# Will this change to a Trainium2 kernel pass its check?

The kernel runs 3 model parts in a row (whispd, granmoe, helium) on the 8 cores of one Trainium2 chip. It is written with Tile and Bass and kept as a source tree under src/, which a build step joins into one file. The check builds it, runs it in the instruction-level simulator with the race detector on, and compares the outputs with a reference. The source before the change passes.

## The change

~~~diff
--- a/src/schedule.py
+++ b/src/schedule.py
@@ -39,63 +39,67 @@
 def self_attention(k, index):
     t = k.t
     wait(k, k.pe, ("consts.pool", 1), ("consts.dve", 2))
+    warm.spin(k, 30, bank=3)
     norms.statistics(k, index)
     norms.normalize(k)
+    cross_kv.turned(k, 0, index)
+    cross_kv.lifted(k, 0)
     norms.first_gains(k)
     qkv.seed(k)
     biases.keys(k)
     norms.turn_in(k)
+    cross_kv.product_keys(k, 0, index)
+    cross_kv.keys_copied(k, 0)
+    cross_kv.product_values(k, 0, index)
+    cross_kv.values_copied(k, 0)
     qkv.queries(k, index)
     qkv.keys(k, index)
-    cross_kv.turned(k, 0, index)
-    cross_kv.lifted(k, 0)
+    qkv.values(k, index)
     self_attn.scores(k)
     self_attn.maxima(k)
     consts.below_keys(k, 0, 3)
-    qkv.values(k, index)
     self_attn.rows(k)
     biases.values(k)
     self_attn.shift(k)
-    cross_kv.product_keys(k, 0, index)
-    self_attn.mix(k)
-    cross_kv.keys_copied(k, 0)
     cross_kv.turned(k, 1, index)
     cross_kv.lifted(k, 1)
-    cross_kv.product_values(k, 0, index)
-    cross_kv.values_copied(k, 0)
+    self_attn.mix(k)
+    warm.spin(k, 8, bank=2)
     self_attn.turned(k)
     out_proj.gather(k, "heads", t.mix_t, t.mix_all, ("self.dve", 7))
     source_tiles(k, index)
     out_proj.project(k, "heads", index, "wo", 2, t.mix_all)
 def source_tiles(k, index):
-    for i in range(1, 5):
+    for i in range(1, 4):
         cross_kv.turned(k, i + 1, index)
         cross_kv.lifted(k, i + 1)
         cross_kv.product_keys(k, i, index)
         cross_kv.keys_copied(k, i)
         cross_kv.product_values(k, i, index)
         cross_kv.values_copied(k, i)
+        if i == 1:
+            consts.below_keys(k, 3, 7)
         if i == 2:
-            consts.below_keys(k, 3, 7)
             out_proj.seed_x(k, index)
-        if i == 3:
-            cross_kv.piece(k, 0)
-            consts.below_keys(k, 7, 12)
+    cross_kv.turned(k, 5, index)
+    cross_kv.lifted(k, 5)
+    cross_kv.piece(k, 0)
+    consts.below_keys(k, 7, 12)
     norms.other_gains(k)
 def cross_attention(k, index):
     t = k.t
+    cross_kv.product_keys(k, 4, index)
+    cross_kv.product_values(k, 4, index)
+    cross_q.seed(k)
+    norms.before_cross(k)
+    cross_kv.keys_copied(k, 4)
+    cross_kv.values_copied(k, 4)
     cross_kv.product_keys(k, 5, index)
+    cross_q.emit(k, index)
     cross_kv.product_values(k, 5, index)
-    cross_q.seed(k)
-    wait(k, k.pe, ("kv.vals", 5))
-    warm.spin(k, 6, bank=3)
-    norms.before_cross(k)
     cross_kv.keys_copied(k, 5)
     cross_kv.values_copied(k, 5)
     cross_kv.piece(k, 1)
-    cross_q.emit(k, index)
-    wait(k, k.pe, ("kv.keys", 10))
-    warm.spin(k, 8, bank=6)
     cross_attn.emit(k, lambda: out_proj.seed_bias(k))
     cross_attn.finish(k)
     out_proj.gather(k, "heads2", t.mix_t2, t.mix_all2, ("cross.mix_t", 1))
--- a/src/whispd/cross_kv.py
+++ b/src/whispd/cross_kv.py
@@ -9,7 +9,7 @@
 OWN = 6
 PIECES = ((0, 4), (4, 6))
 KEYS = (6, 5)
-VALUES = (3, 2, 3, 2, 3, 7)
+VALUES = (0, 2, 3, 2, 7, 7)
 def values(t, i):
     return t.values_c[:, i, 0 : HEADS * WIDE].rearrange("p (h e) -> p h e", h=HEADS)
 def turned(k, i, index):
@@ -34,7 +34,7 @@
     t, mem_t = k.t, k.t.mem_t[:, i % 2]
     if i == 0:
         need(k, k.pe, index, "wcv.0")
-    wait(k, k.pe, ("kv.vals", max(i - 1, 0)))
+    wait(k, k.pe, ("kv.vals", 5 if i == 5 else max(i - 1, 0)), ("kv.mem_t", 6 if i == 4 else i + 1))
     chain(k.pe, k.ps[VALUES[i]][:, 0:192], [(mem_t[:, c, :], t.wcv[:, c, :]) for c in range(6)], opens=True).then_inc(k.sem("kv.pv"), 1)
 def keys_copied(k, i):
     wait(k, k.dve, ("kv.pk", i + 1), ("bias.dve", 2))
--- a/src/whispd/loads.py
+++ b/src/whispd/loads.py
@@ -27,12 +27,12 @@
     mem = [Load(f"mem.{a}", k.t.mem[:, a:b, :], mem[:, a:b, :]) for a, b in ((0, 1), (1, 3), (3, 6))]
     return [
         Load("x", k.t.x[:], k.ins["whispd_x"].rearrange("(p r) d -> r p d", p=2)),
+        mem[0],
+        *_rows(k, "wck", "w_ck"),
+        *_rows(k, "wcv", "w_cv"),
         *_rows(k, "wq", "w_q"),
         *_rows(k, "wk", "w_k"),
         *_rows(k, "wv", "w_v"),
-        mem[0],
-        *_rows(k, "wck", "w_ck"),
-        *_rows(k, "wcv", "w_cv"),
         *mem[1:],
         *_rows(k, "wo", "w_o", 2),
         *_rows(k, "wcq", "w_cq"),
--- a/src/whispd/norms.py
+++ b/src/whispd/norms.py
@@ -28,6 +28,7 @@
     k.dve.wait_ge(k.sem("gains.dve"), 2)
     k.act.wait_ge(k.sem("gains.dve"), 2)
 def before_cross(k):
+    wait(k, k.pe, ("kv.vals", 4))
     prenorm.residual(k, "ln_c", residual(k, "heads"), _of(k, c.GAIN_C), _of(k, c.BIAS_C), 2, k.t.h_t[:, :, 0:96])
 def before_mlp(k):
     prenorm.residual(k, "ln_m", residual(k, "heads2"), _of(k, c.GAIN_M), _of(k, c.BIAS_M), 2, k.t.h_t[:, :, 0:96])
--- a/src/whispd/out_proj.py
+++ b/src/whispd/out_proj.py
@@ -7,7 +7,7 @@
 HALVES = ((0, 0, 512), (1, 512, 768))
 def seed_x(k, index):
     need(k, k.pe, index, "x")
-    wait(k, k.pe, ("vec.values", 48), ("bias.dve", 3))
+    wait(k, k.pe, ("vec.values", 48), ("bias.dve", 3), ("kv.vals", 1))
     x = k.t.x[:].rearrange("q p d -> q (p d)")
     for bank, lo, hi in HALVES:
         out = k.ps[bank][0:ROWS, 0 : hi - lo]
~~~

## Review

The diff reorders emission in src/schedule.py and changes VALUES and a wait in src/whispd/cross_kv.py. cross_kv.py sets the banks and semaphores of the source tiles. Which banks, tiles and semaphores does each step of a source tile read, write, wait on and increment?

~~~text
$ cat -n src/whispd/cross_kv.py | sed -n '1,75p'
1	from src.common import exchange
2	from src.common.matmul import chain
3	from src.common.order import wait
4	from src.common.stream import need
5	from src.common.transpose import turn
6	from src.whispd import biases
7	from src.whispd.config import E, HEADS, WIDE
8	from src.whispd.qkv import pair_and_third
9	OWN = 6
10	PIECES = ((0, 4), (4, 6))
11	KEYS = (6, 5)
12	VALUES = (3, 2, 3, 2, 3, 7)
13	def values(t, i):
14	    return t.values_c[:, i, 0 : HEADS * WIDE].rearrange("p (h e) -> p h e", h=HEADS)
15	def turned(k, i, index):
16	    t = k.t
17	    need(k, k.pe, index, f"mem.{(0, 1, 1, 3, 3, 3)[i]}")
18	    wait(k, k.pe, ("kv.mem_t", i))
19	    turn(k.pe, [(k.pb[7][:, c * 128 : c * 128 + 128], t.mem[:, i, c:768:6]) for c in range(6)], t.ident).then_inc(k.sem("kv.turned"), 1)
20	def lifted(k, i):
21	    t = k.t
22	    wait(k, k.act, ("kv.turned", i + 1), ("kv.pv", max(i - 1, 0)))
23	    k.act.copy(out=t.mem_t[:, i % 2], in_=k.pb[7][:, 0:768].rearrange("p (c r) -> p c r", c=6)).then_inc(k.sem("kv.mem_t"), 1)
24	def product_keys(k, i, index):
25	    t, ps, mem_t = k.t, k.ps[KEYS[i % 2]], k.t.mem_t[:, i % 2]
26	    if i == 0:
27	        need(k, k.pe, index, "wck.0")
28	        wait(k, k.pe, ("bias.dve", 2))
29	    wait(k, k.pe, ("kv.keys", max(2 * i - 2, 0)), ("kv.mem_t", i + 1))
30	    for n, (out, cols) in enumerate(pair_and_third(ps, 128)):
31	        last = chain(k.pe, out, [(t.wck[:, c, cols], mem_t[:, c, :]) for c in range(6)], opens=n == 0)
32	    last.then_inc(k.sem("kv.pk"), 1)
33	def product_values(k, i, index):
34	    t, mem_t = k.t, k.t.mem_t[:, i % 2]
35	    if i == 0:
36	        need(k, k.pe, index, "wcv.0")
37	    wait(k, k.pe, ("kv.vals", max(i - 1, 0)))
38	    chain(k.pe, k.ps[VALUES[i]][:, 0:192], [(mem_t[:, c, :], t.wcv[:, c, :]) for c in range(6)], opens=True).then_inc(k.sem("kv.pv"), 1)
39	def keys_copied(k, i):
40	    wait(k, k.dve, ("kv.pk", i + 1), ("bias.dve", 2))
41	    biases.keys_out(k, k.t.keys_c[0:E, i], k.ps[KEYS[i % 2]], 0, 128, k.sem("kv.keys"))
42	def values_copied(k, i):
43	    wait(k, k.act, ("kv.pv", i + 1))
44	    by_head = k.ps[VALUES[i]][:, 0:192].rearrange("r (h e) -> r h e", h=HEADS)
45	    k.act.copy(out=values(k.t, i)[:, :, 0:E], in_=by_head).then_inc(k.sem("kv.vals"), 1)
46	def piece(k, n):
47	    t, (lo, hi) = k.t, PIECES[n]
48	    wait(k, k.pool, ("kv.keys", 2 * hi), ("kv.vals", hi))
49	    flat = lambda ap: ap.rearrange("p i h e -> p (i h e)")
50	    exchange.across_halves(k, f"kv.in{n}", [
51	        (flat(t.keys_c[0:E, OWN + lo : OWN + hi]), flat(t.keys_c[0:E, lo:hi])),
52	        tuple(t.values_c[:, a + lo : a + hi].rearrange("p i w -> p (i w)") for a in (OWN, 0)),
53	    ])
~~~

The file shows that turned writes pb[7], lifted copies pb[7] to mem_t[i % 2] on act, and products of keys go to banks 6 and 5, of values to VALUES. With the diff, values use banks 0, 2, 3, 2, 7, 7. Since norms steps now stand between source-tile steps, what banks and waits do src/whispd/norms.py steps have?

~~~text
$ cat -n src/whispd/norms.py | sed -n '1,50p'
1	from src.common import prenorm
2	from src.common.order import wait
3	from src.common.stream import need
4	from src.whispd import config as c
5	from src.whispd.out_proj import residual
6	def _of(k, first):
7	    return k.t.gains[:, first : first + 6]
8	def _tiles(k):
9	    return [[(k.t.x[:, i, lo : lo + 384], lo, []) for lo in (0, 384)] for i in range(2)]
10	def statistics(k, index):
11	    need(k, k.dve, index, "x")
12	    prenorm.statistics(k, "ln_a", _tiles(k))
13	def normalize(k):
14	    prenorm.normalize(k, "ln_a", _tiles(k))
15	def first_gains(k):
16	    t = k.t
17	    k.dve.wait_ge(k.sem("vec.gain"), 32)
18	    k.dve.tensor_copy(out=t.gains[:, 0:12], in_=t.gains_in[:, 0:12]).then_inc(k.sem("gains.dve"), 1)
19	def turn_in(k):
20	    t = k.t
21	    k.dve.wait_ge(k.sem("gains.dve"), 1)
22	    k.act.wait_ge(k.sem("gains.dve"), 1)
23	    ready = [[("ln_a.dve", 8 + 2 * i), ("consts.pool", 1)] for i in range(2)]
24	    prenorm.transposed(k, "ln_a", 2, _of(k, c.GAIN_A), _of(k, c.BIAS_A), 2, t.h_t, ready)
25	def other_gains(k):
26	    wait(k, k.dve, ("vec.cross", 48), ("vec.mlp", 80))
27	    k.dve.tensor_copy(out=k.t.gains[:, 12:36], in_=k.t.gains_in[:, 12:36]).then_inc(k.sem("gains.dve"), 1)
28	    k.dve.wait_ge(k.sem("gains.dve"), 2)
29	    k.act.wait_ge(k.sem("gains.dve"), 2)
30	def before_cross(k):
31	    prenorm.residual(k, "ln_c", residual(k, "heads"), _of(k, c.GAIN_C), _of(k, c.BIAS_C), 2, k.t.h_t[:, :, 0:96])
32	def before_mlp(k):
33	    prenorm.residual(k, "ln_m", residual(k, "heads2"), _of(k, c.GAIN_M), _of(k, c.BIAS_M), 2, k.t.h_t[:, :, 0:96])
~~~

The changed VALUES puts tiles in banks 0 and 7, so the complete set of PSUM bank users matters. Which lines over the whole of src/ name a PSUM bank through ps, pb or a bank argument?

~~~text
$ grep -rnE '\b(ps|pb|pf)\[|bank' src
src/main.py:15:    slab, banks = arena.slab(nc)
src/main.py:16:    with slab, banks as psum:
src/schedule.py:91:    warm.spin(k, 6, bank=3)
src/schedule.py:98:    warm.spin(k, 8, bank=6)
src/schedule.py:103:    warm.spin(k, 36, bank=3)
src/schedule.py:110:    warm.spin(k, NORM, bank=3)
src/schedule.py:133:    warm.spin(k, 16, bank=3)
src/schedule.py:136:    warm.spin(k, 16, bank=4)
src/schedule.py:147:    warm.spin(k, 12, bank=7)
src/common/warm.py:1:def spin(k, count, bank=7):
src/common/warm.py:3:        k.pe.matmul(k.ps[bank][:, 0:128], lhsT=k.t.ident[:], rhs=k.t.ident[:], start=True, stop=True, skip_group_check=True)
src/common/arena.py:26:def banks(psum):
src/common/arena.py:34:        nc.psum_tensor("banks", [128, 8 * 512], F32),
src/common/context.py:9:        self.ps, self.pb = arena.banks(psum)
src/common/prenorm.py:27:def normalize_banks(k, name, tile):
src/common/prenorm.py:35:def transposed(k, name, m, gain, bias, bank, out, ready_at):
src/common/prenorm.py:40:            dst = k.pb[bank + part]
src/common/prenorm.py:46:        src = k.pb[bank][:, c * rows : (c + 1) * rows]
src/common/prenorm.py:50:        src = k.pb[bank + 1][:, (c - 3) * rows : (c - 2) * rows]
src/common/prenorm.py:52:def residual(k, name, tile, gain, bias, bank, out):
src/common/prenorm.py:54:    normalize_banks(k, name, tile)
src/common/prenorm.py:55:    transposed(k, name, 1, gain, bias, bank, out, [[(name + ".dve", 5), (name + ".act", 3)]])
src/whispd/cross_attn.py:15:    bank = k.ps[2 + n % RING]
src/whispd/cross_attn.py:22:    chain(k.pe, bank[0:ROWS, :].rearrange("q (i r) -> q i r", i=4), [(t.queries_c[:, h, :], t.keys_c[:, 4 * j : 4 * j + 4, h, :])], opens=True).then_inc(k.sem("cross.s"), 1)
src/whispd/cross_attn.py:25:    softmax.negated_max(k.dve, t.neg9[:, at : at + 1], bank[0:ROWS, :]).then_inc(k.sem("cross.max"), 1)
src/whispd/cross_attn.py:32:    src = k.ps[4][E : E + 1, h * 96 : h * 96 + 96]
src/whispd/cross_attn.py:36:    k.act.copy(out=k.t.queries_c[E : E + 1, h, :], in_=k.ps[4][E : E + 1, h * 96 : h * 96 + 96]).then_inc(k.sem("cross.row"), 1)
src/whispd/cross_attn.py:39:    bank = k.ps[SHIFTED[u % 2]]
src/whispd/cross_attn.py:43:        last = k.pe.matmul(bank[:, i * 96 : i * 96 + 96], lhsT=t.keys_c[:, 4 * j + i, h, :], rhs=t.queries_c[:, h, :], start=i == 0, stop=True, skip_group_check=True)
src/whispd/cross_attn.py:47:    softmax.weights(k.act, out, bank[:, 0:384].rearrange("r (i q) -> r i q", i=4), SCALE).then_inc(k.sem("cross.exp"), 1)
src/whispd/cross_attn.py:53:        last = chain(k.pe, k.ps[6][0:ROWS, h * WIDE : h * WIDE + WIDE], [(t.probs_c[:, h, i, :], values(t, i)[:, h, :])], opens=h == 0 and i == 0)
src/whispd/cross_attn.py:62:            warm.spin(k, 4, bank=6)
src/whispd/cross_attn.py:85:    mixed = k.ps[6][0:ROWS, 0 : HEADS * WIDE].rearrange("q (h e) -> q h e", h=HEADS)
src/whispd/cross_attn.py:88:    turn(k.pe, [(k.pb[2][0:32, j * 96 : j * 96 + 96], t.mixed[:, j:192:6]) for j in range(6)], t.ident).then_inc(k.sem("cross.turned"), 1)
src/whispd/cross_attn.py:90:    k.dve.tensor_copy(out=t.mix_t2[:], in_=k.pb[2][0:32, 0:576]).then_inc(k.sem("cross.mix_t"), 1)
src/whispd/cross_q.py:9:    for i, (out, cols) in enumerate(pair_and_third(k.ps[4], 96)):
src/whispd/cross_q.py:12:    t, ps = k.t, k.ps[4]
src/whispd/cross_q.py:21:    k.act.copy(out=t.queries_c[0:E, 0:3:2, :], in_=ps[0:E, 0:192].rearrange("e (h q) -> e h q", h=2)).then_inc(k.sem("cq.act"), 1)
src/whispd/cross_q.py:22:    k.act.copy(out=t.queries_c[0:E, 1, :], in_=ps[E : 2 * E, 0:96]).then_inc(k.sem("cq.act"), 1)
src/whispd/cross_kv.py:19:    turn(k.pe, [(k.pb[7][:, c * 128 : c * 128 + 128], t.mem[:, i, c:768:6]) for c in range(6)], t.ident).then_inc(k.sem("kv.turned"), 1)
(155 lines in all)
~~~

The norms lines show turn_in calling prenorm.transposed at bank 2 and before_cross calling prenorm.residual at bank 2; the grep shows bank + 1 is written too, and 155 matches exceed the printed list, so bank users are not complete. What orders the transposes, the act and dve reads and the normalization in src/common/prenorm.py?

~~~text
$ cat -n src/common/prenorm.py | sed -n '1,60p'
1	from src.common.kinds import ADD, FN, MUL, SUB
2	from src.common.order import wait
3	from src.common.transpose import turn
4	EPS = 1e-5
5	def statistics(k, name, tiles):
6	    t, d = k.t, k.sem(name + ".dve")
7	    for i, tile in enumerate(tiles):
8	        for j, (src, _, waits) in enumerate(tile):
9	            wait(k, k.dve, *waits)
10	            k.dve.bn_stats(out=t.ln_stats[:, i, j, :], in_=src).then_inc(d, 1)
11	        k.dve.wait_ge(d, 3 * i + 2)
12	        k.dve.bn_aggr(out=t.ln_mean[:, i, :], in_=t.ln_stats[:, i].rearrange("p a b -> p (a b)")).then_inc(d, 1)
13	        rstd(k, name, i)
14	def rstd(k, name, i):
15	    t, a = k.t, k.sem(name + ".act")
16	    wait(k, k.act, (name + ".dve", 3 * i + 3))
17	    k.act.activation(out=t.ln_rstd[:, i : i + 1], in_=t.ln_mean[:, i, 1:2], func=FN.Ln, bias=EPS).then_inc(a, 1)
18	    k.act.wait_ge(a, 2 * i + 1)
19	    k.act.activation(out=t.ln_rstd[:, i : i + 1], in_=t.ln_rstd[:, i : i + 1], func=FN.Exp, scale=-0.5).then_inc(a, 1)
20	def normalize(k, name, tiles):
21	    t, d = k.t, k.sem(name + ".dve")
22	    for i, tile in enumerate(tiles):
23	        k.dve.wait_ge(k.sem(name + ".act"), 2 * i + 2)
24	        for src, first, _ in tile:
25	            xn = t.xn[:, i, first : first + src.shape[-1]]
26	            k.dve.tensor_scalar(out=xn, in0=src, scalar1=t.ln_mean[:, i, 0:1], scalar2=t.ln_rstd[:, i : i + 1], op0=SUB, op1=MUL).then_inc(d, 1)
27	def normalize_banks(k, name, tile):
28	    t, d = k.t, k.sem(name + ".dve")
29	    (one, _, _), (two, first, _) = tile
30	    k.dve.wait_ge(k.sem(name + ".act"), 2)
31	    k.dve.scalar_tensor_tensor(out=t.ln_shift[:], in0=t.ln_mean[:, 0, 0:1], scalar=-1.0, in1=t.ln_rstd[:, 0:1], op0=MUL, op1=MUL).then_inc(d, 1)
32	    k.dve.tensor_scalar(out=t.xn[:, 0, 0:first], in0=one, scalar1=t.ln_mean[:, 0, 0:1], scalar2=t.ln_rstd[:, 0:1], op0=SUB, op1=MUL).then_inc(d, 1)
33	    wait(k, k.act, (name + ".dve", 4))
34	    k.act.activation(out=t.xn[:, 0, first:768], in_=two, func=FN.Identity, scale=t.ln_rstd[:, 0:1], bias=t.ln_shift[:, 0:1]).then_inc(k.sem(name + ".act"), 1)
35	def transposed(k, name, m, gain, bias, bank, out, ready_at):
36	    t, rows = k.t, 96 * m
37	    for i in range(m):
38	        wait(k, k.pe, *ready_at[i])
39	        for part in (0, 1):
40	            dst = k.pb[bank + part]
41	            last = turn(k.pe, [(dst[:, c * rows + i * 96 : c * rows + i * 96 + 96], t.xn[:, i, 3 * part + c : 768 : 6]) for c in range(3)], t.ident)
42	            if i == m - 1:
43	                last.then_inc(k.sem(name + ".pe"), 1)
44	    k.dve.wait_ge(k.sem(name + ".pe"), 1)
45	    for c in range(3):
46	        src = k.pb[bank][:, c * rows : (c + 1) * rows]
47	        k.dve.tensor_scalar(out=out[:, c, :], in0=src, scalar1=gain[:, c : c + 1], scalar2=bias[:, c : c + 1], op0=MUL, op1=ADD).then_inc(k.sem(name + ".lo"), 1)
48	    k.act.wait_ge(k.sem(name + ".pe"), 2)
49	    for c in range(3, 6):
50	        src = k.pb[bank + 1][:, (c - 3) * rows : (c - 2) * rows]
51	        k.act.activation(out=out[:, c, :], in_=src, func=FN.Identity, scale=gain[:, c : c + 1], bias=bias[:, c : c + 1]).then_inc(k.sem(name + ".hi"), 1)
52	def residual(k, name, tile, gain, bias, bank, out):
53	    statistics(k, name, [tile])
54	    normalize_banks(k, name, tile)
55	    transposed(k, name, 1, gain, bias, bank, out, [[(name + ".dve", 5), (name + ".act", 3)]])
56	ORDER = (0, 3, 1, 4, 2, 5)
57	def ready(k, engine, name, c):
58	    engine.wait_ge(k.sem(name + (".lo" if c < 3 else ".hi")), c % 3 + 1)
~~~

The diff moves steps inside src/schedule.py. What is the old order of self_attention, source_tiles and cross_attention, and what runs before and after them?

~~~text
$ cat -n src/schedule.py | sed -n '20,99p'
20	    settle(k)
21	def enter(k, every):
22	    stream.issue(k, every, 0, 1)
23	    vectors.fetch(k, k.sp, "gain", loads.group(k, "gain"))
24	    stream.issue(k, every, 1)
25	    tables.logs(k)
26	    k.locate()
27	    vectors.fetch(k, k.pool, "keys", loads.group(k, "keys"))
28	    consts.emit(k)
29	    vectors.fetch(k, k.pool, "values", loads.group(k, "values"))
30	    exchange.meet(k)
31	    for name in ("cross", "mlp"):
32	        vectors.fetch(k, k.pool, name, loads.group(k, name))
33	    vectors.fetch(k, k.pool, "granmoe", granmoe_loads.vectors(k))
34	    vectors.fetch(k, k.pool, "helium", helium_loads.vectors(k))
35	def whispd(k, index):
36	    self_attention(k, index)
37	    cross_attention(k, index)
38	    feed_forward(k, index)
39	def self_attention(k, index):
40	    t = k.t
41	    wait(k, k.pe, ("consts.pool", 1), ("consts.dve", 2))
42	    norms.statistics(k, index)
43	    norms.normalize(k)
44	    norms.first_gains(k)
45	    qkv.seed(k)
46	    biases.keys(k)
47	    norms.turn_in(k)
48	    qkv.queries(k, index)
49	    qkv.keys(k, index)
50	    cross_kv.turned(k, 0, index)
51	    cross_kv.lifted(k, 0)
52	    self_attn.scores(k)
53	    self_attn.maxima(k)
54	    consts.below_keys(k, 0, 3)
55	    qkv.values(k, index)
56	    self_attn.rows(k)
57	    biases.values(k)
58	    self_attn.shift(k)
59	    cross_kv.product_keys(k, 0, index)
60	    self_attn.mix(k)
61	    cross_kv.keys_copied(k, 0)
62	    cross_kv.turned(k, 1, index)
63	    cross_kv.lifted(k, 1)
64	    cross_kv.product_values(k, 0, index)
65	    cross_kv.values_copied(k, 0)
66	    self_attn.turned(k)
67	    out_proj.gather(k, "heads", t.mix_t, t.mix_all, ("self.dve", 7))
68	    source_tiles(k, index)
69	    out_proj.project(k, "heads", index, "wo", 2, t.mix_all)
70	def source_tiles(k, index):
71	    for i in range(1, 5):
72	        cross_kv.turned(k, i + 1, index)
73	        cross_kv.lifted(k, i + 1)
74	        cross_kv.product_keys(k, i, index)
75	        cross_kv.keys_copied(k, i)
76	        cross_kv.product_values(k, i, index)
77	        cross_kv.values_copied(k, i)
78	        if i == 2:
79	            consts.below_keys(k, 3, 7)
80	            out_proj.seed_x(k, index)
81	        if i == 3:
82	            cross_kv.piece(k, 0)
83	            consts.below_keys(k, 7, 12)
84	    norms.other_gains(k)
85	def cross_attention(k, index):
86	    t = k.t
87	    cross_kv.product_keys(k, 5, index)
88	    cross_kv.product_values(k, 5, index)
89	    cross_q.seed(k)
90	    wait(k, k.pe, ("kv.vals", 5))
91	    warm.spin(k, 6, bank=3)
92	    norms.before_cross(k)
93	    cross_kv.keys_copied(k, 5)
94	    cross_kv.values_copied(k, 5)
95	    cross_kv.piece(k, 1)
96	    cross_q.emit(k, index)
97	    wait(k, k.pe, ("kv.keys", 10))
98	    warm.spin(k, 8, bank=6)
99	    cross_attn.emit(k, lambda: out_proj.seed_bias(k))
~~~

Since product_values 0 moves to bank 0 and sits before qkv.queries and the self_attn steps, the self side matters. Which PSUM banks and semaphores do the lines of src/whispd/self_attn.py name?

~~~text
$ grep -rnE '^def |k?\.?ps\[|k\.pb\[|wait\(|then_inc|wait_ge|^[A-Z]+ =|need\(' src/whispd/self_attn.py
7:SHIFTED = (4, 2)
8:def scores(k):
11:    wait(k, pe, ("consts.pool", 3), ("consts.dve", 3), ("qkv.act", 2), ("qkv.dve", 2))
15:        chain(pe, ps[bank][0:ROWS, 0 : n * 192].rearrange("q (h r) -> q h r", h=n), [(ident, wide)], opens=True)
17:            last = chain(pe, ps[bank][0:ROWS, i * 192 : i * 192 + 192], [(t.queries[:, h, :], t.keys[:, h, :])])
18:        last.then_inc(k.sem("self.pe"), 1)
19:def maxima(k):
22:    k.dve.wait_ge(done, 1)
23:    softmax.negated_max(k.dve, t.neg[:, 0:2], ps[4][0:ROWS, 0:384].rearrange("q (h r) -> q h r", h=2)).then_inc(dve, 1)
24:    k.dve.wait_ge(done, 2)
25:    softmax.negated_max(k.dve, t.neg[:, 2:3], ps[2][0:ROWS, 0:192]).then_inc(dve, 1)
26:def rows(k):
29:    wait(k, pe, ("self.dve", 2))
31:        last = softmax.max_row(pe, ps[5][E : E + 1, h * 96 : h * 96 + 96], t.neg[:, h : h + 1], t.ident)
32:    last.then_inc(done, 1)
33:    k.act.wait_ge(done, 3)
34:    k.act.copy(out=t.queries[E : E + 1], in_=ps[5][E : E + 1, 0:288].rearrange("e (h q) -> e h q", h=3)).then_inc(k.sem("self.act"), 1)
35:def shift(k):
41:        chain(pe, ps[bank][0:ROWS, 0:288].rearrange("r (h q) -> r h q", h=3), [(t.ident[0:ROWS, 0:ROWS], hidden)], opens=True)
42:    wait(k, pe, ("self.act", 1))
45:            last = chain(pe, ps[bank][0:ROWS, h * 96 : h * 96 + 96], [(t.keys[:, h, j * 96 : j * 96 + 96], t.queries[:, h, :])])
46:        last.then_inc(done, 1)
47:        k.act.wait_ge(done, 4 + j)
48:        softmax.weights(k.act, t.probs[:, j, :], ps[bank][0:ROWS, 0:288], SCALE).then_inc(k.sem("self.act"), 1)
49:def mix(k):
52:    wait(k, pe, ("qkv.act", 3))
54:        wait(k, pe, ("self.act", 2 + j))
56:            last = chain(pe, ps[5][0:ROWS, h * WIDE : h * WIDE + WIDE], [(t.probs[:, j, h * 96 : h * 96 + 96], t.values[:, j, h, :])], opens=j == 0 and h == 0)
57:    last.then_inc(done, 1)
58:    wait(k, k.dve, ("self.pe", 6), ("bias.dve", 3))
59:    mixed = ps[5][0:ROWS, 0 : HEADS * WIDE].rearrange("q (h e) -> q h e", h=HEADS)
61:def turned(k):
63:    wait(k, k.pe, ("self.dve", 6))
64:    turn(k.pe, [(k.pb[4][0:32, j * 96 : j * 96 + 96], t.mixed[:, j:192:6]) for j in range(6)], t.ident).then_inc(done, 1)
65:    k.dve.wait_ge(done, 7)
66:    k.dve.tensor_copy(out=t.mix_t[:], in_=k.pb[4][0:32, 0:576]).then_inc(k.sem("self.dve"), 1)
~~~

The diff moves qkv.queries, keys and values relative to the source-tile products. Which banks do the steps of src/whispd/qkv.py write, and what do they wait for?

~~~text
$ cat -n src/whispd/qkv.py | sed -n '1,70p'
1	from src.common.kinds import ds
2	from src.common.matmul import chain, row
3	from src.common.order import wait
4	from src.common.prenorm import ORDER, ready
5	from src.common.stream import need
6	from src.whispd import biases
7	from src.whispd.config import B_Q, E, ROWS
8	def pair_and_third(bank, n):
9	    return ((bank[:, 0:n], slice(0, 2 * E)), (bank[0:E, n : 2 * n], slice(2 * E, 3 * E)))
10	def seed(k):
11	    wait(k, k.pe, ("vec.keys", 48))
12	    for i, (out, cols) in enumerate(pair_and_third(k.ps[4], ROWS)):
13	        row(k.pe, out, k.t.rows[0:1, B_Q + cols.start : B_Q + cols.stop], k.t.ones[0:1, 0:ROWS], opens=i == 0)
14	def queries(k, index):
15	    t, act, bank = k.t, k.sem("qkv.act"), k.ps[4]
16	    need(k, k.pe, index, "wq.0")
17	    mine = ds(k.at.pe_rows, ROWS)
18	    for out, cols in pair_and_third(bank, ROWS):
19	        for c in ORDER:
20	            if cols.start == 0:
21	                ready(k, k.pe, "ln_a", c)
22	            last = chain(k.pe, out, [(t.wq[:, c, cols], t.h_t[:, c, mine])])
23	    last.then_inc(k.sem("qkv.pe"), 1)
24	    k.act.wait_ge(k.sem("qkv.pe"), 1)
25	    k.act.copy(out=t.queries[0:E, 0:3:2, :], in_=bank[0:E, 0 : 2 * ROWS].rearrange("e (h q) -> e h q", h=2)).then_inc(act, 1)
26	    k.act.copy(out=t.queries[0:E, 1, :], in_=bank[E : 2 * E, 0:ROWS]).then_inc(act, 1)
27	def keys(k, index):
28	    t, pe = k.t, k.pe
29	    need(k, pe, index, "wk.0")
30	    for i, (out, cols) in enumerate(pair_and_third(k.ps[2], 2 * ROWS)):
31	        last = chain(pe, out, [(t.wk[:, c, cols], t.h_t[:, c, :]) for c in range(6)], opens=i == 0)
32	    last.then_inc(k.sem("qkv.pe"), 1)
33	    wait(k, k.dve, ("qkv.pe", 2), ("bias.dve", 2))
34	    biases.keys_out(k, t.keys[0:E], k.ps[2], 1, 2 * ROWS, k.sem("qkv.dve"))
35	def values(k, index):
36	    t, pe, bank = k.t, k.pe, k.ps[3]
37	    need(k, pe, index, "wv.0")
38	    for j in range(2):
39	        last = chain(pe, bank[0:ROWS, j * 192 : j * 192 + 192], [(t.h_t[:, c, j * 96 : j * 96 + 96], t.wv[:, c, :]) for c in range(6)], opens=j == 0)
40	    last.then_inc(k.sem("qkv.pe"), 1)
41	    k.act.wait_ge(k.sem("qkv.pe"), 3)
42	    k.act.copy(out=t.values[:, :, :, 0:E], in_=bank[0:ROWS, 0:384].rearrange("r (j h e) -> r j h e", j=2, h=3)).then_inc(k.sem("qkv.act"), 1)
~~~

self_attn lines 29-66 show mix awaiting self.act 3 before spin in bank 2, and prenorm 49-51 with norms 24 show act reading bank 3, clear of product_values 0 in bank 0. The diff drops the wait on kv.keys 10 before cross_attn.emit. Do src/whispd/cross_attn.py lines order banks 5, 6 and 7 after keys_copied 4, keys_copied 5 and values_copied 5?

~~~text
$ cat -n src/whispd/cross_attn.py | sed -n '1,80p'
1	from concourse import mybir
2	from src.common import exchange, softmax, warm
3	from src.common.kinds import FREE
4	from src.common.matmul import chain
5	from src.common.order import wait
6	from src.common.transpose import turn
7	from src.whispd.config import E, HEADS, ROWS, SCALE, TILES, WIDE
8	from src.whispd.cross_kv import values
9	ROUNDS = 3
10	ORDER = ((0, 0), (0, 1), (1, 0), (1, 1), (0, 2), (1, 2), (2, 0), (2, 1), (2, 2))
11	RING = 2
12	SHIFTED = (5, 7)
13	def scores(k, n):
14	    t, (h, j) = k.t, ORDER[n]
15	    bank = k.ps[2 + n % RING]
16	    if n < ORDER.index((0, j)) + 1:
17	        wait(k, k.pe, *(((("cq.act", 2), ("kv.keys", 8), ("consts.below", 12)), (("kv.keys", 12),), ())[j]))
18	        if j:
19	            exchange.landed(k, k.pe, f"kv.in{j - 1}", 2 * exchange.EACH)
20	    if n >= RING:
21	        wait(k, k.pe, ("cross.max", n - RING + 1))
22	    chain(k.pe, bank[0:ROWS, :].rearrange("q (i r) -> q i r", i=4), [(t.queries_c[:, h, :], t.keys_c[:, 4 * j : 4 * j + 4, h, :])], opens=True).then_inc(k.sem("cross.s"), 1)
23	    k.dve.wait_ge(k.sem("cross.s"), n + 1)
24	    at = ROUNDS * h + j
25	    softmax.negated_max(k.dve, t.neg9[:, at : at + 1], bank[0:ROWS, :]).then_inc(k.sem("cross.max"), 1)
26	    if j == ROUNDS - 1:
27	        k.dve.wait_ge(k.sem("cross.max"), n + 1)
28	        k.dve.tensor_reduce(out=t.neg[:, h : h + 1], in_=t.neg9[:, 3 * h : 3 * h + 3], axis=FREE, op=mybir.AluOpType.min).then_inc(k.sem("cross.min"), 1)
29	def max_row(k, h):
30	    t = k.t
31	    wait(k, k.pe, ("cross.min", h + 1), ("cross.row", h))
32	    src = k.ps[4][E : E + 1, h * 96 : h * 96 + 96]
33	    softmax.max_row(k.pe, src, t.neg[:, h : h + 1], t.ident).then_inc(k.sem("cross.r"), 1)
34	def row_copy(k, h):
35	    k.act.wait_ge(k.sem("cross.r"), h + 1)
36	    k.act.copy(out=k.t.queries_c[E : E + 1, h, :], in_=k.ps[4][E : E + 1, h * 96 : h * 96 + 96]).then_inc(k.sem("cross.row"), 1)
37	def shifted(k, h, j):
38	    t, u = k.t, ROUNDS * h + j
39	    bank = k.ps[SHIFTED[u % 2]]
40	    wait(k, k.pe, ("cross.exp", u - 1) if u >= 2 else ("kv.vals", 6))
41	    wait(k, k.pe, ("cross.row", h + 1))
42	    for i in range(4):
43	        last = k.pe.matmul(bank[:, i * 96 : i * 96 + 96], lhsT=t.keys_c[:, 4 * j + i, h, :], rhs=t.queries_c[:, h, :], start=i == 0, stop=True, skip_group_check=True)
44	    last.then_inc(k.sem("cross.st"), 1)
45	    k.act.wait_ge(k.sem("cross.st"), u + 1)
46	    out = t.probs_c[:, h, 4 * j : 4 * j + 4, :]
47	    softmax.weights(k.act, out, bank[:, 0:384].rearrange("r (i q) -> r i q", i=4), SCALE).then_inc(k.sem("cross.exp"), 1)
48	def mix(k, h):
49	    t = k.t
50	    for i in range(TILES):
51	        if i % 4 == 0:
52	            wait(k, k.pe, ("cross.exp", ROUNDS * h + i // 4 + 1))
53	        last = chain(k.pe, k.ps[6][0:ROWS, h * WIDE : h * WIDE + WIDE], [(t.probs_c[:, h, i, :], values(t, i)[:, h, :])], opens=h == 0 and i == 0)
54	    if h == HEADS - 1:
55	        last.then_inc(k.sem("cross.pv"), 1)
56	def emit(k, beside):
57	    for n in range(7):
58	        scores(k, n)
59	        if n == 1:
60	            beside()
61	        if 1 < n < 6:
62	            warm.spin(k, 4, bank=6)
63	    max_row(k, 0)
64	    row_copy(k, 0)
65	    shifted(k, 0, 0)
66	    scores(k, 7)
67	    max_row(k, 1)
68	    row_copy(k, 1)
69	    shifted(k, 0, 1)
70	    scores(k, 8)
71	    shifted(k, 0, 2)
72	    shifted(k, 1, 0)
73	    mix(k, 0)
74	    shifted(k, 1, 1)
75	    shifted(k, 1, 2)
76	    max_row(k, 2)
77	    row_copy(k, 2)
78	    mix(k, 1)
79	    for j in range(ROUNDS):
80	        shifted(k, 2, j)
~~~

The diff reorders the loads, and copies to keys_c, values_c and mem_t start earlier, so shared SBUF bytes are an open hazard. Which lines of src/ touch values_c, keys_c, mem_t, wck and wcv?

~~~text
$ grep -rnE 'values_c|keys_c|mem_t|wck|wcv|def need|xn\b.*=|"x"|below_keys|kv\.(vals|keys)' src
src/schedule.py:49:    qkv.keys(k, index)
src/schedule.py:54:    consts.below_keys(k, 0, 3)
src/schedule.py:61:    cross_kv.keys_copied(k, 0)
src/schedule.py:65:    cross_kv.values_copied(k, 0)
src/schedule.py:75:        cross_kv.keys_copied(k, i)
src/schedule.py:77:        cross_kv.values_copied(k, i)
src/schedule.py:79:            consts.below_keys(k, 3, 7)
src/schedule.py:83:            consts.below_keys(k, 7, 12)
src/schedule.py:90:    wait(k, k.pe, ("kv.vals", 5))
src/schedule.py:93:    cross_kv.keys_copied(k, 5)
src/schedule.py:94:    cross_kv.values_copied(k, 5)
src/schedule.py:97:    wait(k, k.pe, ("kv.keys", 10))
src/common/stream.py:19:def need(k, engine, index, name):
src/common/consts.py:15:    dve.memset(t.values_c[:, 0:6, 64:208], 1.0)
src/common/consts.py:25:def below_keys(k, lo, hi):
src/common/consts.py:26:    k.dve.memset(k.t.keys_c[64:128, lo:hi], 1.0).then_inc(k.sem("consts.below"), hi - lo)
src/common/prenorm.py:25:            xn = t.xn[:, i, first : first + src.shape[-1]]
src/common/prenorm.py:26:            k.dve.tensor_scalar(out=xn, in0=src, scalar1=t.ln_mean[:, i, 0:1], scalar2=t.ln_rstd[:, i : i + 1], op0=SUB, op1=MUL).then_inc(d, 1)
src/common/prenorm.py:32:    k.dve.tensor_scalar(out=t.xn[:, 0, 0:first], in0=one, scalar1=t.ln_mean[:, 0, 0:1], scalar2=t.ln_rstd[:, 0:1], op0=SUB, op1=MUL).then_inc(d, 1)
src/common/prenorm.py:34:    k.act.activation(out=t.xn[:, 0, first:768], in_=two, func=FN.Identity, scale=t.ln_rstd[:, 0:1], bias=t.ln_shift[:, 0:1]).then_inc(k.sem(name + ".act"), 1)
src/whispd/cross_attn.py:17:        wait(k, k.pe, *(((("cq.act", 2), ("kv.keys", 8), ("consts.below", 12)), (("kv.keys", 12),), ())[j]))
src/whispd/cross_attn.py:22:    chain(k.pe, bank[0:ROWS, :].rearrange("q (i r) -> q i r", i=4), [(t.queries_c[:, h, :], t.keys_c[:, 4 * j : 4 * j + 4, h, :])], opens=True).then_inc(k.sem("cross.s"), 1)
src/whispd/cross_attn.py:40:    wait(k, k.pe, ("cross.exp", u - 1) if u >= 2 else ("kv.vals", 6))
src/whispd/cross_attn.py:43:        last = k.pe.matmul(bank[:, i * 96 : i * 96 + 96], lhsT=t.keys_c[:, 4 * j + i, h, :], rhs=t.queries_c[:, h, :], start=i == 0, stop=True, skip_group_check=True)
src/whispd/cross_kv.py:14:    return t.values_c[:, i, 0 : HEADS * WIDE].rearrange("p (h e) -> p h e", h=HEADS)
src/whispd/cross_kv.py:18:    wait(k, k.pe, ("kv.mem_t", i))
src/whispd/cross_kv.py:23:    k.act.copy(out=t.mem_t[:, i % 2], in_=k.pb[7][:, 0:768].rearrange("p (c r) -> p c r", c=6)).then_inc(k.sem("kv.mem_t"), 1)
src/whispd/cross_kv.py:25:    t, ps, mem_t = k.t, k.ps[KEYS[i % 2]], k.t.mem_t[:, i % 2]
src/whispd/cross_kv.py:27:        need(k, k.pe, index, "wck.0")
src/whispd/cross_kv.py:29:    wait(k, k.pe, ("kv.keys", max(2 * i - 2, 0)), ("kv.mem_t", i + 1))
src/whispd/cross_kv.py:31:        last = chain(k.pe, out, [(t.wck[:, c, cols], mem_t[:, c, :]) for c in range(6)], opens=n == 0)
src/whispd/cross_kv.py:34:    t, mem_t = k.t, k.t.mem_t[:, i % 2]
src/whispd/cross_kv.py:36:        need(k, k.pe, index, "wcv.0")
src/whispd/cross_kv.py:37:    wait(k, k.pe, ("kv.vals", max(i - 1, 0)))
src/whispd/cross_kv.py:38:    chain(k.pe, k.ps[VALUES[i]][:, 0:192], [(mem_t[:, c, :], t.wcv[:, c, :]) for c in range(6)], opens=True).then_inc(k.sem("kv.pv"), 1)
src/whispd/cross_kv.py:39:def keys_copied(k, i):
src/whispd/cross_kv.py:41:    biases.keys_out(k, k.t.keys_c[0:E, i], k.ps[KEYS[i % 2]], 0, 128, k.sem("kv.keys"))
src/whispd/cross_kv.py:42:def values_copied(k, i):
src/whispd/cross_kv.py:45:    k.act.copy(out=values(k.t, i)[:, :, 0:E], in_=by_head).then_inc(k.sem("kv.vals"), 1)
src/whispd/cross_kv.py:48:    wait(k, k.pool, ("kv.keys", 2 * hi), ("kv.vals", hi))
(66 lines in all)
~~~

cross_attn lines 16-19 and 40 await kv.keys 12 and kv.vals 6 before banks 6, 5 and 7. The grep shows a dve memset on values_c at src/common/consts.py line 15, while values_copied 0 now precedes scores, whose waits include consts.dve 3. Which count does that memset raise, and on what does values_copied 0 depend?

~~~text
$ cat -n src/common/consts.py | sed -n '1,40p'
1	from src.common.kinds import ADD, FREE, GE, NE
2	from src.common.order import wait
3	HIDDEN = -float(2**100)
4	def emit(k):
5	    t, dve, pool, d = k.t, k.dve, k.pool, k.sem("consts.dve")
6	    dve.memset(t.ident[:], 0.0)
7	    dve.memset(t.mask[:, 0:192], 0.0)
8	    dve.memset(t.mask[:, 192:288], HIDDEN)
9	    dve.memset(t.mask_t[:, 0:2, :], 0.0)
10	    dve.memset(t.mask_t[:, 2, :], HIDDEN).then_inc(d, 1)
11	    dve.memset(t.ones_col[:], 1.0)
12	    dve.memset(t.quarter[:], 0.25)
13	    dve.memset(t.ones[:], 1.0).then_inc(d, 1)
14	    dve.memset(t.values[:, :, :, 64], 1.0)
15	    dve.memset(t.values_c[:, 0:6, 64:208], 1.0)
16	    for tensor, value in ((t.keys, 1.0), (t.queries, 0.0), (t.queries_c, 0.0)):
17	        last = dve.memset(tensor[64:128], value)
18	    last.then_inc(d, 1)
19	    wait(k, pool, ("consts.dve", 1))
20	    selects = ((t.ident[:], NE, 1, 128), (t.mask[:, 96:192], GE, 1, 96), (t.mask_t[:, 1, :], GE, -1, 96))
21	    for step, (out, op, sign, n) in enumerate(selects):
22	        wait(k, pool, ("consts.pool", step))
23	        fill = 1.0 if op == NE else HIDDEN
24	        pool.affine_select(out=out, in_=out, compare_op=op, fill=fill, base=0, pattern=[[-sign, n]], channel_multiplier=sign).then_inc(k.sem("consts.pool"), 1)
25	def below_keys(k, lo, hi):
26	    k.dve.memset(k.t.keys_c[64:128, lo:hi], 1.0).then_inc(k.sem("consts.below"), hi - lo)
27	def emit_folds(k):
28	    t, dve, d = k.t, k.dve, k.sem("consts.dve")
29	    with k.nc.allow_low_precision(reason="sums of one 1 and zeros"):
30	        for out, rows, n in ((t.fold24, 96, 24), (t.fold16, 128, 16), (t.fold3, 24, 3)):
31	            copies = t.ident[0:rows, 0:rows].rearrange("r (c i) -> r i c", i=n)
32	            dve.tensor_reduce(out=out[:], in_=copies, axis=FREE, op=ADD).then_inc(d, 1)
33	        dve.tensor_tensor(out=t.batch[:], in0=t.ident[0:64, 0:24], in1=t.ident[0:64, 32:56], op=ADD).then_inc(d, 1)
~~~

consts.py line 18 raises consts.dve to 3 after that memset; product_values 0 follows the bias.dve 2 wait of product_keys 0 on PE, likely later on dve than the memset. The loads order changed with wck and wcv ahead of wq. How does need in src/common/stream.py derive a count or queue from the load order?

~~~text
$ cat -n src/common/stream.py | sed -n '1,60p'
1	RING, TRICKLE = 8, 3
2	class Load:
3	    def __init__(self, name, dst, src, after=(), trickle=False):
4	        self.name, self.dst, self.src, self.after, self.trickle = name, dst, src, after, trickle
5	def slot(k, i):
6	    return k.sem(f"stream.{i % RING}")
7	def complete(k, engine, i):
8	    engine.wait_ge(slot(k, i), 16 * (i // RING + 1))
9	def issue(k, loads, first=0, end=None):
10	    for i, load in list(enumerate(loads))[first:end]:
11	        for name, count in load.after:
12	            k.sp.wait_ge(k.sem(name), count)
13	        ahead = i - (TRICKLE if load.trickle else RING)
14	        if ahead >= 0:
15	            complete(k, k.sp, ahead)
16	        if load.trickle and i >= RING:
17	            complete(k, k.sp, i - RING)
18	        k.sp.dma_start(out=load.dst, in_=load.src).then_inc(slot(k, i), 16)
19	def need(k, engine, index, name):
20	    complete(k, engine, index[name])
~~~

mem_t, keys_c and values_c are written earlier in the changed order, and wck and wcv are loaded earlier. Which lines over src/ place these tiles, and what shape or offset do they give beside wq, x, xn and h_t?

~~~text
$ grep -rnE '(^|[^.a-z_0-9])"?(mem|mem_t|keys_c|values_c|wck|wcv|wq|wk|wv|wo|xn|h_t|x)"?( ?[:=(] ?[^=]|", )|_rows\(|slab' src
src/main.py:15:    slab, banks = arena.slab(nc)
src/main.py:16:    with slab, banks as psum:
src/schedule.py:69:    out_proj.project(k, "heads", index, "wo", 2, t.mix_all)
src/common/arena.py:31:def slab(nc):
src/common/arena.py:33:        nc.sbuf_tensor("slab", [128, END - FIRST], mybir.dt.uint8),
src/common/prenorm.py:25:            xn = t.xn[:, i, first : first + src.shape[-1]]
src/whispd/cross_kv.py:25:    t, ps, mem_t = k.t, k.ps[KEYS[i % 2]], k.t.mem_t[:, i % 2]
src/whispd/cross_kv.py:34:    t, mem_t = k.t, k.t.mem_t[:, i % 2]
src/whispd/handover.py:9:def _rows(rank, lo, hi):
src/whispd/handover.py:14:        a, b = _rows(rank, lo, hi)
src/whispd/plan.py:5:    ("wq", [128, 6, 192], BF16),
src/whispd/plan.py:6:    ("wk", [128, 6, 192], BF16),
src/whispd/plan.py:7:    ("wv", [128, 6, 192], BF16),
src/whispd/plan.py:8:    ("mem", [128, 6, 768], BF16),
src/whispd/plan.py:9:    ("wck", [128, 6, 192], BF16),
src/whispd/plan.py:10:    ("wcv", [128, 6, 192], BF16),
src/whispd/plan.py:11:    ("wo", [128, 6, 768], BF16),
src/whispd/plan.py:25:    ("x", [96, 2, 768], BF16),
src/whispd/plan.py:26:    ("xn", [96, 2, 768], BF16),
src/whispd/plan.py:27:    ("h_t", [128, 6, 192], BF16),
src/whispd/plan.py:43:    ("keys_c", [128, 12, 3, 128], BF16),
src/whispd/plan.py:44:    ("values_c", [128, 12, 208], BF16),
src/whispd/plan.py:45:    ("mem_t", [128, 2, 6, 128], BF16),
src/whispd/out_proj.py:11:    x = k.t.x[:].rearrange("q p d -> q (p d)")
src/whispd/loads.py:20:def _rows(k, dst, name, pieces=1, after=(), trickle=False):
src/whispd/loads.py:24:    mem = k.ins["whispd_mem"].rearrange("(p i) d -> p i d", p=128)
src/whispd/loads.py:27:    mem = [Load(f"mem.{a}", k.t.mem[:, a:b, :], mem[:, a:b, :]) for a, b in ((0, 1), (1, 3), (3, 6))]
src/whispd/loads.py:29:        Load("x", k.t.x[:], k.ins["whispd_x"].rearrange("(p r) d -> r p d", p=2)),
src/whispd/loads.py:30:        *_rows(k, "wq", "w_q"),
src/whispd/loads.py:31:        *_rows(k, "wk", "w_k"),
src/whispd/loads.py:32:        *_rows(k, "wv", "w_v"),
src/whispd/loads.py:34:        *_rows(k, "wck", "w_ck"),
src/whispd/loads.py:35:        *_rows(k, "wcv", "w_cv"),
src/whispd/loads.py:37:        *_rows(k, "wo", "w_o", 2),
src/whispd/loads.py:38:        *_rows(k, "wcq", "w_cq"),
src/whispd/loads.py:39:        *_rows(k, "wco", "w_co", 6, trickle=True),
src/whispd/loads.py:40:        *_rows(k, "wup", "w_up", 6, trickle=True),
src/helium/tokens.py:12:    x = k.pb[2][:, 0 : CHUNKS * B].rearrange("p (c b) -> p c b", c=CHUNKS)
src/helium/qkv.py:34:    return tensor[:].rearrange("p (b x) -> p b x", x=STEP)[:, :, 0:33:32]
~~~

stream.py lines 6-20 derive slot and count from each load's index, so reordered loads keep their guards; plan.py lists the tiles with shapes but shows no byte offsets. Tile lifetimes, the after conditions of later loads, cross_q.py and the truncated list of bank users stay open. Do bank sharing, the memset order and the engine queues hold?

## Verdict

1. The change starts source tile 0 before self-attention, delays products of tile 5 and moves value banks to 0, 2, 3, 2, 7, 7.
2. Bank 3: turn_in is still read by act (prenorm 49-51) when product_values 0 may run. That product now uses bank 0; qkv.values follows queries, which await .lo and .hi counts. Closed.
3. Bank 0: seed_x gains kv.vals 1. Closed against tile 0; the full list of bank users was truncated.
4. Bank 7: product_values 4 awaits kv.mem_t 6, the lifted copy of tile 5; product_values 5 awaits kv.vals 5. Closed.
5. Banks 2 and 3 before ln_c: kv.vals 4 covers values 2 and 3. The spin in bank 2 follows mix, which awaits self.act 3. Closed.
6. Dropped kv.keys 10 wait: cross_attn 17 awaits kv.keys 12 before the first bank 6 spin; line 40 awaits kv.vals 6 for bank 7. Closed.
7. mem_t: lifted awaits kv.pv i-1, so the previous user of the half is done. Closed.
8. values_c memset (consts 15): issued on dve in enter, likely ahead of the bias.dve 2 increment which reaches act through PE. Weighs most; likely ordered.
9. Loads: stream.py counts follow the index. Closed.
10. Queues: values_copied 4 follows before_cross on act, and PE awaits kv.vals 5 only after cross_q.emit; no cycle seen.
11. Open: cross_q, SBUF offsets, later loads' after conditions. Weighed as likely unaffected.

Forecast: passes.

## The check

~~~text
tile_stack_whispd_granmoe_helium.py: 46 modules, 1620 lines
Relative error of output 0 in the simulator: 4.685e-03
Relative error of output 1 in the simulator: 5.063e-03
Relative error of output 2 in the simulator: 6.052e-03
1 passed
~~~

## What the pass rests on

The check passed with relative errors from 4.685e-03 to 6.052e-03 and gave no reason. The new bank 7 value product after turned 5 rests on the kv.mem_t 6 term, since kv.vals 3 and kv.mem_t 5 are both reached before lifted 5 ends. Does the check fail when product_values 4 no longer waits for that copy?

product_values 4 opens ps[7] on PE, while lifted 5 reads the turned tile 5 from pb[7] on act. The kv.mem_t 6 wait makes PE hold until that copy is complete. With i + 1 in its place the wait is kv.mem_t 5, the copy of tile 4, which product_keys 4 already awaits; kv.vals 3 comes from act before lifted 5. Nothing else in the lines read orders the PE write after the act read, so the race detector should report bank 7.

~~~diff
--- a/src/whispd/cross_kv.py
+++ b/src/whispd/cross_kv.py
@@ -34,7 +34,7 @@
     t, mem_t = k.t, k.t.mem_t[:, i % 2]
     if i == 0:
         need(k, k.pe, index, "wcv.0")
-    wait(k, k.pe, ("kv.vals", 5 if i == 5 else max(i - 1, 0)), ("kv.mem_t", 6 if i == 4 else i + 1))
+    wait(k, k.pe, ("kv.vals", 5 if i == 5 else max(i - 1, 0)), ("kv.mem_t", i + 1))
     chain(k.pe, k.ps[VALUES[i]][:, 0:192], [(mem_t[:, c, :], t.wcv[:, c, :]) for c in range(6)], opens=True).then_inc(k.sem("kv.pv"), 1)
 def keys_copied(k, i):
     wait(k, k.dve, ("kv.pk", i + 1), ("bias.dve", 2))
~~~

Likely a data race: the simulator should stop with RaceCondition on PSUM bank 7, between the PE matmul of product_values 4 at cross_kv.py line 38 and the act copy of lifted 5 at line 23.

~~~text
tile_stack_whispd_granmoe_helium.py: 46 modules, 1620 lines
E   concourse.bass_interp.WorkerRaceCondition: Worker process crashed during simulation: 3 (exit code 1), 4 (exit code 1), 6 (exit code 1), 7 (exit code 1)
E   Worker 3 raised bass_rust.PsumBankConflict: PSUM bank conflict (core 2): PE WRITE(banks) and the earlier Activation READ(banks) both use PSUM bank 7, partitions 0-31, and nothing orders them: the earlier instruction is Activation instruction #23 and engine PE is only synchronized with Activation instructions through #21. Two engines may not access one 2048-byte PSUM bank within the same 32-partition quadrant at the same time, reads included and whether or not their bytes overlap (here partitions 0-127 on Activation and 0-127 on PE): the bank is one single-ported RAM per partition and the hardware does not arbitrate. On trn2 the NEFF runs to completion and NRT reports TRAINIUM_NC_ERROR_TYPE_PSUM_COLLISION (NRT_EXEC_COMPLETED_WITH_ERR, code 1004), a colliding read can return corrupted data and a colliding Activation or DVE write is mostly dropped; measured for every pairing of a PE write, an Activation read or write and a DVE read or write in one block, clean across quadrants and across banks. Order the two with a semaphore wait, or put them on different banks. (neuron-cc's schedul
E   Prior Instruction I-3462 : ACT TensorCopy wait:S[kv.pv]>=4 out=[dt.bfloat16@timed_kernel/mem_t_140_set+768:[[1536, 128], [1, 768]]] in=[dt.bfloat16@banks_set+7168:[[8192, 128], [1, 768]]]  update:S[kv.mem_t]++1 layer=timed_kernel
E   Current Instruction I-5040 :  PE Matmult wait:S[kv.mem_t]>=5 out=[dt.float32@banks_set+3584:[[4096, 128], [1, 192]]] in=[dt.bfloat16@timed_kernel/wcv_109_set:[[1152, 128], [1, 192]], dt.bfloat16@timed_kernel/mem_t_140_set:[[1536, 128], [1, 128]]] start_tensor_calc=True stop_tensor_calc=False tile_size=(128, 128) tile_position=(0, 0)  layer=timed_kernel
E   Prior READ AP: PhysicalAccessPattern(ap=[[8192, 128], [1, 768]], offset=7168, dtype=dt.bfloat16, dynamic_ap_info=None, memref='banks', memsetref='banks_set', shape_register=None, bass_ap=None)
E   Current WRITE AP: PhysicalAccessPattern(ap=[[4096, 128], [1, 192]], offset=3584, dtype=dt.float32, dynamic_ap_info=None, memref='banks', memsetref='banks_set', shape_register=None, bass_ap=None)
E   Prior Instruction Traceback:
E     File "test_sim_stack_whispd_granmoe_helium.py", line 1161, in test_tile_stack_whispd_granmoe_helium
E       _rtest()
E     File "test_sim_stack_whispd_granmoe_helium.py", line 867, in test_tile_stack_whispd_granmoe_helium
E       _ret = tile_stack_whispd_granmoe_helium_kernel(tc, ins, outs)
E     File "src/main.py:19, in tile_stack_whispd_granmoe_helium_kernel
E       schedule__emit(k)
E     File "src/schedule.py:17, in schedule__emit
E       schedule__whispd(k, index)
E     File "src/schedule.py:36, in schedule__whispd
E       schedule__self_attention(k, index)
E     File "src/schedule.py:70, in schedule__self_attention
E       schedule__source_tiles(k, index)
E     File "src/schedule.py:85, in schedule__source_tiles
E       whispd_cross_kv__lifted(k, 5)
E     File "src/whispd/cross_kv.py:23, in whispd_cross_kv__lifted
E       k.act.copy(out=t.mem_t[:, i % 2], in_=k.pb[7][:, 0:768].rearrange("p (c r) -> p c r", c=6)).then_inc(k.sem("kv.mem_t"), 1)
E   Current Instruction Traceback:
E     File "test_sim_stack_whispd_granmoe_helium.py", line 1161, in test_tile_stack_whispd_granmoe_helium
E       _rtest()
E     File "test_sim_stack_whispd_granmoe_helium.py", line 867, in test_tile_stack_whispd_granmoe_helium
E       _ret = tile_stack_whispd_granmoe_helium_kernel(tc, ins, outs)
E     File "src/main.py:19, in tile_stack_whispd_granmoe_helium_kernel
E       schedule__emit(k)
E     File "src/schedule.py:17, in schedule__emit
E       schedule__whispd(k, index)
E     File "src/schedule.py:37, in schedule__whispd
E       schedule__cross_attention(k, index)
E     File "src/schedule.py:92, in schedule__cross_attention
E       whispd_cross_kv__product_values(k, 4, index)
E     File "src/whispd/cross_kv.py:38, in whispd_cross_kv__product_values
E       common_matmul__chain(k.pe, k.ps[whispd_cross_kv__VALUES[i]][:, 0:192], [(mem_t[:, c, :], t.wcv[:, c, :]) for c in range(6)], opens=True).then_inc(k.sem("kv.pv"), 1)
E     File "src/common/matmul.py:4, in common_matmul__chain
E       last = pe.matmul(out, lhsT=lhs_t, rhs=rhs, start=opens and i == 0, stop=i == len(pairs) - 1, skip_group_check=True)
E   (The other workers' errors are in this exception's `raised`, and on stderr.)
1 failed
~~~

## Why

In src/whispd/cross_kv.py, lifted 5 reads tile 5 from bank 7 on act, and the change puts product_values 4 in that bank on PE. Its new wait for kv.mem_t 6 holds the PE write until that copy is done. With kv.mem_t 5 instead, the check failed on bank 7: PE was synchronized with act only through instruction #21, and the read was #23. The runs do not isolate the other waits and orders, such as kv.vals 1 in seed_x or bank 0 for product_values 0.

To carry away: in the versions that passed, the value products in bank 7 came after a PE wait for kv.mem_t 6, which in the old source stood in product_keys 5, and the version whose product_values 4 waited for kv.mem_t 5 failed.

Read before the verdict: src/whispd/cross_kv.py:1-75, src/whispd/norms.py:1-50, src/common/prenorm.py:1-60, src/schedule.py:20-99, src/whispd/qkv.py:1-70, src/whispd/cross_attn.py:1-80, src/common/consts.py:1-40, src/common/stream.py:1-60.
